# Will this change to a Trainium2 kernel pass its check?

The kernel runs 3 model parts in a row (internvit, dcn, santa) on the 8 cores of one Trainium2 chip. It is written with Tile and Bass and kept as a source tree under src/, which a build step joins into one file. The check builds it, runs it in the instruction-level simulator with the race detector on, and compares the outputs with a reference. The source before the change passes.

## The change

~~~diff
--- a/src/dcn/flow.py
+++ b/src/dcn/flow.py
@@ -1,19 +1,21 @@
 from src import results
 from src.dcn import first, rest
 from src.dcn.norm import Norm
+from src.internvit import back
 def columns(env):
     ring, sb = env.banks.ring("dcn"), env.sb
     first.own_columns(env)
     first.cross(env, ring)
     env.exchange.scatter(sb["dcn_x1r"][:], sb["dcn_x1"][:])
+    back.send_part(env, 1)
     first.deep(env, ring)
     env.exchange.scatter(sb["dcn_hid1r"][:], sb["dcn_hid1"][:])
 def branches(env):
     ring, norm = env.banks.ring("dcn"), Norm(env, env.banks.ring("dcn_small"))
-    env.stream.enter("dcn_cross1", depth=8, behind="third left")
-    env.stream.enter("dcn_deep2", depth=4)
+    env.stream.enter("dcn_cross1", depth=8, behind="third left", upto="sa_wdown_5")
     rest.cross1(env, ring, norm)
     rest.deep2(env, ring, norm)
+    env.stream.enter("dcn_deep2", depth=8, after=["dcn_hid2s"])
     norm.inverse()
     return ring, norm
 def last(env, ring, norm):
--- a/src/internvit/back.py
+++ b/src/internvit/back.py
@@ -21,6 +21,9 @@
         up.gelu(m)
     mlp.down(env, 0, banks[5:] + banks[:5])
     send_part(env, 0)
+    env.exchange.leave()
+    env.order.mark("part0 left", env.exchange.left)
+    env.stream.enter("iv_up1", depth=8, behind="part0 left", upto="sa_wdown_1")
 def second_half(env):
     banks = env.banks.ids("iv_mlp")
     mlp.up(env, 1, banks[1:])
@@ -28,7 +31,6 @@
     finish.total(env, 0, env.banks.ring("iv_small"))
     env.exchange.gather(env.sb["dcn_xT"][:], env.sb["iv_yT0"][:], "R p c t -> S p R c t")
     mlp.down(env, 1, banks)
-    send_part(env, 1)
     warm.keep(env, banks[2], 2, env.sb["iv_hid1_0"][:])
 def finish_second(env):
     finish.total(env, 1, env.banks.ring("y0_1"))
--- a/src/internvit/front.py
+++ b/src/internvit/front.py
@@ -63,10 +63,10 @@
 def send_mix(env, half):
     sb = env.sb
     env.exchange.scatter(sb[f"iv_mixr{half}"][:], sb["iv_mixT"][:, half])
-    if half == 0:
-        env.stream.enter("iv_attend0", depth=8, after=["iv_mixr0"], upto="dcn_wd3_7")
-    else:
-        env.stream.enter("iv_up0", depth=8, after=["iv_h2all0", "iv_mixr1"], upto="sa_wup_7")
+    env.exchange.leave()
+    env.order.mark(f"mix{half} left", env.exchange.left)
+    stage, upto = (("iv_attend0", "sa_wup_1"), ("iv_up0", "sa_wup_12"))[half]
+    env.stream.enter(stage, depth=8, behind=f"mix{half} left", upto=upto)
 def attention(env, units, steps, folds):
     first = Project(env, 0, units)
     steps |= {
--- a/src/santa/flow.py
+++ b/src/santa/flow.py
@@ -19,15 +19,16 @@
             dcn.join(others, chunks, ps)
     y0.turn()
     statistics.variance()
+    statistics.send()
     y0.copy(1)
     y0.turn()
     y0.copy(2)
     results.turn_y1(env)
     y0.turn()
     y0.copy(3)
+    results.clear_y2(env)
     results.send_second_half_of_y0(env)
     y0.store([(results.Y0[1], env.outs[0], CUTS[1])], ["sa_hall"])
-    results.clear_y2(env)
 def perceptron(env):
     sb, banks = env.sb, env.banks.ids("sa_up")
     results.send(env, results.Y1)
--- a/src/santa/norm.py
+++ b/src/santa/norm.py
@@ -29,7 +29,8 @@
             self.nc.tensor.matmul(out, self.weights, self.sb["sa_sq"][:, m, :], start=m == 0, stop=m == HALF - 1)
         for i, ps in enumerate((self.means, self.squares)):
             self.nc.scalar.copy(stats[:, i, :], ps[0:1].rearrange("p s t -> p (s t)"))
-        self.env.exchange.gather(self.sb["sa_statsr"][:], stats[:], "R p k t -> S p R k t")
+    def send(self):
+        self.env.exchange.gather(self.sb["sa_statsr"][:], self.sb["sa_stats"][:], "R p k t -> S p R k t")
 class Spread:
     def __init__(self, env):
         self.env, self.nc, self.sb = env, env.nc, env.sb
--- a/src/schedule.py
+++ b/src/schedule.py
@@ -57,7 +57,7 @@
         front.attention(env, units, steps, folds)
     with meet([sb[n][:] for n in ("iv_h2all1", "iv_recv0")], 2, "second"):
         back.first_half(env)
-    with meet([sb[n][:] for n in ("dcn_xT", "iv_recv1", "dcn_hid1r", "dcn_x1r")], 4, "third"):
+    with meet([sb[n][:] for n in ("dcn_xT", "dcn_x1r", "iv_recv1", "dcn_hid1r")], 4, "third"):
         back.second_half(env)
         dcn_flow.columns(env)
     env.order.mark("third left", env.exchange.left)
~~~

## Review

The diff moves dcn_x1r ahead of iv_recv1 in the third meeting's list in src/schedule.py, and moves results.clear_y2 in src/santa/flow.py. Around that hunk of src/schedule.py: which list of tiles and which count does meet get, and which steps surround the meetings?

~~~text
$ cat -n src/schedule.py | sed -n '1,80p'
1	from contextlib import ExitStack
2	from src import results
3	from src.common import consts, vectors
4	from src.common.arena import Arena
5	from src.common.banks import Banks
6	from src.common.env import Env
7	from src.common.kinds import ENG, PSUM
8	from src.common.tables import LN_EXP
9	from src.dcn import config as dcn_config
10	from src.dcn import first as dcn_first
11	from src.dcn import flow as dcn_flow
12	from src.dcn import plan as dcn_plan
13	from src.dcn import weights as dcn_weights
14	from src.internvit import back, front, qkv
15	from src.internvit import config as iv_config
16	from src.internvit import plan as iv_plan
17	from src.internvit import weights as iv_weights
18	from src.santa import config as sa_config
19	from src.santa import flow as sa_flow
20	from src.santa import plan as sa_plan
21	from src.santa import weights as sa_weights
22	STAGES = ["load", "iv_norm", "iv_values", "iv_attend0", "iv_proj0", "iv_proj1", "iv_up0", "iv_down0"]
23	STAGES += ["iv_up1", "iv_finish0", "iv_down1", "dcn_first", "dcn_cross1", "dcn_deep2", "iv_finish1", "dcn_deep3", "dcn_join"]
24	STAGES += ["sa_norm", "sa_up", "sa_down", "sa_finish"]
25	def run(tc, ins, outs):
26	    with ExitStack() as stack:
27	        pool = stack.enter_context(tc.tile_pool(name="arena", bufs=1))
28	        psum = stack.enter_context(tc.tile_pool(name="banks", bufs=1, space=PSUM))
29	        weights = iv_weights.weights(ins) + dcn_weights.weights(ins) + sa_weights.weights(ins)
30	        bufs = consts.buffers(STAGES[0], STAGES[-1]) + vectors.buffers(STAGES[0], STAGES[-1])
31	        bufs += iv_plan.buffers() + dcn_plan.buffers() + sa_plan.buffers() + results.buffers()
32	        bufs += [b for w in weights for b in w.buffers()]
33	        env = Env(tc, ins, outs, Arena(pool, STAGES, bufs), Banks(psum, iv_plan.BANKS, dcn_plan.BANKS, sa_plan.BANKS))
34	        env.stream.add(iv_weights.first_loads(ins), weights)
35	        stack.enter_context(tc.manual_schedule(engines={ENG.PE, ENG.Activation, ENG.DVE, ENG.Pool, ENG.SP}))
36	        setup(env)
37	        layers(env)
38	def setup(env):
39	    env.tables.use(LN_EXP)
40	    env.rank.on(env.nc.scalar)
41	    env.stream.enter("load", depth=8, upto="dcn_wd2_7")
42	    iv_weights.early_vectors(env)
43	    qkv.prepare(env)
44	    for page, prefix, names in (
45	        (0, "internvit", iv_config.VECTORS),
46	        (0, "dcn", dcn_config.VECTORS),
47	        (1, "dcn", dcn_config.MORE_VECTORS),
48	        (1, "santa", sa_config.VECTORS),
49	    ):
50	        for v in names:
51	            env.vectors.load(page, f"{prefix}_{v}", env.ins[f"{prefix}_{v}"][:], env.nc.gpsimd)
52	def layers(env):
53	    sb, meet = env.sb, env.exchange.open
54	    units, steps = front.keys_and_values(env)
55	    with meet([sb[n][:] for n in ("iv_mixr0", "iv_mixr1", "iv_h2all0")], 3, "first"):
56	        folds = [lambda: dcn_first.fold(env, "dcn_wd1"), lambda: dcn_first.fold(env, "dcn_wc0"), lambda: dcn_first.bias_plus_one(env)]
57	        front.attention(env, units, steps, folds)
58	    with meet([sb[n][:] for n in ("iv_h2all1", "iv_recv0")], 2, "second"):
59	        back.first_half(env)
60	    with meet([sb[n][:] for n in ("dcn_xT", "iv_recv1", "dcn_hid1r", "dcn_x1r")], 4, "third"):
61	        back.second_half(env)
62	        dcn_flow.columns(env)
63	    env.order.mark("third left", env.exchange.left)
64	    with meet([sb[n][:] for n in ("dcn_statsr", "dcn_hid2s", "sa_hall", "sa_statsr", results.Y0[1].name)], 6, "fourth"):
65	        ring, norm = dcn_flow.branches(env)
66	        back.finish_second(env)
67	        sa_flow.tokens(env, norm, *dcn_flow.last(env, ring, norm))
68	    with meet([sb[n][:] for n in (results.Y1.name, "sa_recv0", "sa_recv1", results.Y2[0].name)], 5, "fifth"):
69	        sa_flow.perceptron(env)
~~~

Lines 53-69 show meet is env.exchange.open with a tile list and a count, and line 63 marks exchange.left after the third meeting; how the list is used stays unshown there. The diff calls env.exchange.leave and reads env.exchange.left inside open meetings. How does exchange track transfers, slots and departures?

~~~text
$ cat -n src/common/exchange.py | sed -n '1,80p'
1	from contextlib import contextmanager
2	from src.common.rank import CORES, GROUP
3	from src.common.routes import Route, arms
4	class Exchange:
5	    def __init__(self, tc):
6	        self.tc, self.cc, self.left = tc, None, None
7	    @contextmanager
8	    def open(self, landing, transfers, stream):
9	        with self.tc.collective(replica_groups=GROUP, shared_outs=landing, sems=transfers + 1, stream=stream) as self.cc:
10	            self.used, self.sources, self.counted = 0, [], 0
11	            yield
12	            assert self.used == transfers, (self.used, transfers)
13	            if len(self.sources) > self.counted:
14	                self.leave()
15	    def leave(self):
16	        new, self.counted = self.sources[self.counted :], len(self.sources)
17	        inc = len(new) * self.tc.nc.gpsimd.remote_dma_broadcast_local_sem_inc
18	        self.left = self.cc.wait_inc(self.cc.sems[0], inc, acquire_for_writing=new, block_collective=True)
19	    def next_sem(self):
20	        self.used += 1
21	        return self.cc.sems[self.used]
22	    def _broadcast(self, out, mine, **form):
23	        sem = self.next_sem()
24	        inc = self.cc.remote_dma_broadcast_einops(out, mine, remote_sem=sem, local_sem=self.cc.sems[0], **form)
25	        self.sources.append(mine)
26	        self.cc.wait_inc(sem, inc, acquire=[out])
27	    def gather(self, out, mine, pattern="R p f -> S p R f"):
28	        self._broadcast(out, mine, repeat=pattern)
29	    def scatter(self, out, mine, pattern="R p S f -> S p R f"):
30	        self._broadcast(out, mine, rearrange=pattern)
31	    def swap(self, landing, mine, slots=False, ahead=None):
32	        sem, local = self.next_sem(), self.next_sem() if ahead is True else None
33	        for arm, rank in arms(self.tc):
34	            to, out = Route(arm, rank ^ 1), landing[:, rank % 2, :] if slots else landing
35	            self.cc.remote_dma(out, mine, remote_sem=sem, local_sem=local, pid=to.pid, routing_id=to.routing_id, dma_engine_mask=to.engines)
36	            self.cc.wait_inc(sem, Route(arm, rank, rank ^ 1).engines.bit_count(), acquire=[landing])
37	            if ahead not in (None, True):
38	                left, source = ahead
39	                self.cc.wait_inc(left, to.engines.bit_count(), acquire_for_writing=[source], block_collective=True)
40	        return local, mine
41	    def send_to_zero(self, slots, whole, mine):
42	        sem = self.next_sem()
43	        for arm, rank in arms(self.tc):
44	            to = Route(arm, 0)
45	            if rank:
46	                self.cc.remote_dma(slots[rank], mine, remote_sem=sem, pid=to.pid, routing_id=to.routing_id, dma_engine_mask=to.engines)
47	            else:
48	                arrivals = sum(Route(arm, 0, sender).engines.bit_count() for sender in range(1, CORES))
49	                self.cc.wait_inc(sem, arrivals, acquire=[whole])
~~~

Lines 15-18 and 24-26 answer it: broadcasts share sems[0] as local semaphore, each takes its own remote one, and leave waits for the new sources' increments with block_collective. The semantics of that wait are not in those lines. Where does lib define wait_inc, block_collective and shared_outs?

~~~text
$ grep -rnE 'block_collective|shared_outs|def wait_inc' lib/concourse
(library or docs, not printed)
~~~

The same lines of src/common/exchange.py leave the users of these waits open. The diff adds leave and mark calls and new arguments behind and upto to stream.enter. Where in src are leave, mark, behind, upto and send_part set and used?

~~~text
$ grep -rnE 'exchange\.(leave|left|swap|send_to_zero)|order\.|behind|upto|send_part|clear_y2|statsr|sa_stats|dcn_x1r|iv_recv1' src
src/internvit/front.py:67:        env.stream.enter("iv_attend0", depth=8, after=["iv_mixr0"], upto="dcn_wd3_7")
src/internvit/front.py:69:        env.stream.enter("iv_up0", depth=8, after=["iv_h2all0", "iv_mixr1"], upto="sa_wup_7")
src/internvit/back.py:5:def send_part(env, half):
src/internvit/back.py:23:    send_part(env, 0)
src/internvit/back.py:31:    send_part(env, 1)
src/schedule.py:41:    env.stream.enter("load", depth=8, upto="dcn_wd2_7")
src/schedule.py:60:    with meet([sb[n][:] for n in ("dcn_xT", "iv_recv1", "dcn_hid1r", "dcn_x1r")], 4, "third"):
src/schedule.py:63:    env.order.mark("third left", env.exchange.left)
src/schedule.py:64:    with meet([sb[n][:] for n in ("dcn_statsr", "dcn_hid2s", "sa_hall", "sa_statsr", results.Y0[1].name)], 6, "fourth"):
src/dcn/first.py:25:        env.order.mark(weight, first)
src/dcn/norm.py:48:        return self.env.exchange.swap(sb["dcn_statsr"][:], stats[:], ahead=True)
src/dcn/norm.py:57:        mine, other, scratch = (sb[f"dcn_{n}"][:] for n in ("stats", "statsr", "scratch"))
src/dcn/flow.py:8:    env.exchange.scatter(sb["dcn_x1r"][:], sb["dcn_x1"][:])
src/dcn/flow.py:13:    env.stream.enter("dcn_cross1", depth=8, behind="third left")
src/dcn/plan.py:12:        Buf("dcn_x1r", [128, 8, 256], BF16, "iv_up1", "dcn_cross1"),
src/dcn/plan.py:23:        Buf("dcn_statsr", [128, 2, 128], F32, "dcn_cross1", "sa_norm"),
src/dcn/rest.py:14:    nc.vector.tensor_copy(sb["dcn_x1own"][:].rearrange("p (r j) t -> p r (j t)", j=2), sb["dcn_x1r"][:, ds(at, 4), :])
src/dcn/rest.py:18:            chunk(env, ps[:, m - chunks.start, :], "dcn_wc1", arrived(env, "dcn_x1r"), ["dcn_b_c1"], m)
src/dcn/rest.py:37:    env.exchange.swap(env.sb["dcn_hid2s"][:], hid2, slots=True, ahead=ahead)
src/common/stream.py:30:    def enter(self, stage, depth=1, behind=None, after=(), upto=None):
src/common/stream.py:32:        n = next((i for i, name in enumerate(names) if name == upto or plan.at[plan.born[name]] > plan.at[stage]), len(names))
src/common/stream.py:35:            self.issue([(self.env.sb[name][:], src) for name, src in now], depth, behind, [self.env.sb[n][:] for n in after], f"stream_{now[0][0]}")
src/common/stream.py:36:    def issue(self, loads, depth, behind, after, name):
src/common/stream.py:39:            if behind:
src/common/stream.py:40:                self.env.order.hold(section, behind)
src/common/order.py:9:        self.tc.add_manual_dep(inst, self.marks[name].name, SYNC, reason=f"held behind {name}")
src/results.py:31:def clear_y2(env):
src/results.py:42:    env.exchange.send_to_zero(rows.slots(env), rows.whole(env), rows.mine(env))
src/santa/norm.py:26:        stats = self.sb["sa_stats"]
src/santa/norm.py:32:        self.env.exchange.gather(self.sb["sa_statsr"][:], stats[:], "R p k t -> S p R k t")
src/santa/norm.py:38:        mine, other = (self.sb["sa_statsr"][:, h::2].rearrange("p q k t -> p k q t") for h in (0, 1))
src/santa/flow.py:30:    results.clear_y2(env)
src/santa/plan.py:18:        Buf("sa_stats", [1, 2, 48], F32, "sa_norm", "sa_finish"),
src/santa/plan.py:19:        Buf("sa_statsr", [1, 8, 2, 48], F32, "dcn_cross1", "sa_up"),
src/build.py:187:        order.append(name)
~~~

The greps point to lib/concourse/tile.py lines 727-806, where a block_collective wait runs on Pool and holds later sends of its collective, and they list src/results.py lines 31 and 42. The diff puts clear_y2 ahead of send_second_half_of_y0. What do these two write, and where does the send read from?

~~~text
$ cat -n src/results.py | sed -n '1,65p'
1	from src.common.kinds import ENG
2	from src.common.routes import arms
3	from src.common.rows import PairedRows, Rows, SplitRows
4	from src.common.tokens import CUTS
5	from src.santa.config import PAIR
6	Y0 = (PairedRows("y0_0", 1024), PairedRows("y0_1", 1024))
7	Y1, Y2 = SplitRows("y1", 1024), (Rows("y2", 0, 512), Rows("y2", 64, 512))
8	def buffers():
9	    out = [Y0[0].landing("iv_finish1", "sa_finish"), Y0[1].landing("dcn_cross1", "sa_finish"), Y0[1].own("iv_finish1", "sa_up")]
10	    for rows in (Y1, Y2[0]):
11	        out += [rows.landing("sa_norm", "sa_finish"), rows.own("sa_norm", "sa_finish")]
12	    return out
13	def copy_twice(env, rows, ps, first):
14	    first(rows.mine(env), ps)
15	    env.nc.vector.tensor_copy(rows.slots(env)[0], ps)
16	class FirstHalfOfY0:
17	    def __init__(self, env):
18	        self.env, self.ring, self.turned = env, env.banks.ring("y0_0"), []
19	    def turn(self):
20	        q, xT = len(self.turned), self.env.sb["dcn_xT"]
21	        self.turned.append(Y0[0].turn(self.env, self.ring, [xT[:, 2 * q + d] for d in (0, 1)]))
22	    def copy(self, q):
23	        self.env.nc.scalar.copy(self.env.sb["y0_0"][:, q, :], self.turned[q])
24	    def store(self, others, after):
25	        for _, rank in arms(self.env.tc, (ENG.SP,)):
26	            if rank == 0:
27	                self.env.nc.sync.keepalive_nop([self.env.nc.sync.lower_ap(self.env.sb[n][:]) for n in after])
28	                Y0[0].store(self.env, self.env.outs[0], CUTS[0])
29	                for rows, out, cuts in others:
30	                    rows.store(self.env, out, cuts)
31	def clear_y2(env):
32	    for yT in ("sa_yT0", "sa_yT1"):
33	        env.nc.gpsimd.memset(env.sb[yT][:, :, PAIR:], 0.0)
34	def turn_y1(env):
35	    copy_twice(env, Y1, Y1.turn(env, env.banks.ring("y1"), env.sb["dcn_y1"]), env.nc.scalar.copy)
36	def turn_second_half_of_y0(env):
37	    copy_twice(env, Y0[1], Y0[1].turn(env, env.banks.ring("y0_1"), [env.sb["iv_yT1"]]), env.nc.scalar.copy)
38	def send_second_half_of_y0(env):
39	    env.nc.gpsimd.keepalive_nop([env.nc.gpsimd.lower_ap(env.sb["sa_hall"][:])])
40	    send(env, Y0[1])
41	def send(env, rows):
42	    env.exchange.send_to_zero(rows.slots(env), rows.whole(env), rows.mine(env))
43	def store_y1(env):
44	    for _, rank in arms(env.tc, (ENG.SP,)):
45	        if rank == 0:
46	            Y1.store(env, env.outs[1], CUTS[0])
47	def send_y2(env, half):
48	    rows = Y2[half]
49	    copy_twice(env, rows, rows.turn(env, env.banks.ring("y2"), env.sb[f"sa_yT{half}"]), env.nc.vector.tensor_copy)
50	    send(env, rows)
51	def store_y2(env):
52	    for _, rank in arms(env.tc, (ENG.SP, ENG.Activation)):
53	        for i, rows in enumerate(Y2 if rank == 0 else ()):
54	            rows.store(env, env.outs[2], i, PAIR, (env.nc.sync, env.nc.scalar))
~~~

The src grep points from results.py line 42 to a rows module and from stream.enter to src/common/stream.py lines 30-40, where enter stops at upto or at a weight born after the stage. How does issue order the loads: on which engine, with what held behind a mark?

~~~text
$ cat -n src/common/stream.py | sed -n '1,60p'
1	from collections import Counter
2	from src.common.arena import Buf
3	from src.common.kinds import BF16
4	RING = 8
5	class Weight:
6	    def __init__(self, name, w, need, last, per=1, early="load", folded=None):
7	        self.name, self.w, self.per = name, w, per
8	        self.k, self.n = w.shape
9	        self.early, self.need, self.last, self.folded = early, need, last, folded
10	    def buffers(self):
11	        n, shape, whole = self.k // 128 // self.per, [128, self.per, self.n], (self.last, self.need)
12	        ends = [(self.folded, self.folded) if self.folded and 2 * i >= n else whole for i in range(n)]
13	        return [Buf(f"{self.name}_{i}", shape, BF16, None, *ends[i], self.early) for i in range(n)]
14	    def loads(self):
15	        rows = 128 * self.per
16	        for i in range(self.k // rows):
17	            yield f"{self.name}_{i}", self.w[i * rows : (i + 1) * rows, :].rearrange("(c p) n -> p c n", p=128)
18	class Stream:
19	    def __init__(self, env):
20	        self.env = env
21	        self.sems = [env.tc.alloc_semaphore(f"stream{i}") for i in range(RING)]
22	        self.turn = 0
23	        self.waiting, self.per = [], {}
24	    def add(self, first, weights):
25	        self.per = {w.name: w.per for w in weights}
26	        self.waiting = first + [load for w in weights for load in w.loads()]
27	    def chunk(self, name, c):
28	        per = self.per[name]
29	        return self.env.sb[f"{name}_{c // per}"][:, c % per, :]
30	    def enter(self, stage, depth=1, behind=None, after=(), upto=None):
31	        plan, names = self.env.sb.plan, [name for name, _ in self.waiting]
32	        n = next((i for i, name in enumerate(names) if name == upto or plan.at[plan.born[name]] > plan.at[stage]), len(names))
33	        now, self.waiting = self.waiting[:n], self.waiting[n:]
34	        if now:
35	            self.issue([(self.env.sb[name][:], src) for name, src in now], depth, behind, [self.env.sb[n][:] for n in after], f"stream_{now[0][0]}")
36	    def issue(self, loads, depth, behind, after, name):
37	        nc, counts, flying, done = self.env.nc, Counter(), [], {}
38	        with self.env.tc.tile_critical(name=name, done=done) as section:
39	            if behind:
40	                self.env.order.hold(section, behind)
41	            if after:
42	                nc.sync.keepalive_nop([nc.sync.lower_ap(ap) for ap in after])
43	            for out, src in loads:
44	                if len(flying) >= depth:
45	                    nc.sync.wait_ge(*flying[-depth])
46	                sem = self.sems[self.turn % RING]
47	                self.turn += 1
48	                counts[sem.num] += 16
49	                flying.append((sem, counts[sem.num]))
50	                nc.sync.dma_start(out=out, in_=src).then_inc(sem, 16)
51	                done[flying[-1]] = [out, *after]
52	                after = []
~~~

results.py lines 31-33 show clear_y2 writing sa_yT0 and sa_yT1 from column PAIR on gpsimd; lines 38-42 show Pool waiting on sa_hall, then sending rows.mine of Y0[1]. stream.py lines 30-52 put loads on sync in a critical section. The import on results.py line 3 points to src/common/rows.py. Where do mine, slots and whole lie, and what does store read?

~~~text
$ cat -n src/common/rows.py | sed -n '1,80p'
1	from src.common.arena import Buf
2	from src.common.kinds import BF16, P
3	from src.common.rank import CORES
4	from src.common.transpose import turn
5	def blocks(n):
6	    return [slice(i, min(i + 32, n)) for i in range(0, n, 32)]
7	class Rows:
8	    def __init__(self, name, at, width):
9	        self.name, self.width, self.at = name, width, slice(at, at + 64)
10	    def landing(self, first, last):
11	        return Buf(self.name, [P, CORES, self.width], BF16, first, last)
12	    def own(self, first, last):
13	        return Buf(f"{self.name}_own", [P, self.width], BF16, first, last)
14	    def mine(self, env):
15	        return env.sb[f"{self.name}_own"][self.at, :]
16	    def whole(self, env):
17	        return env.sb[self.name][self.at, :, :]
18	    def slots(self, env):
19	        return [env.sb[self.name][self.at, rank, :] for rank in range(CORES)]
20	    def turn(self, env, ring, src):
21	        chunks = src.shape[1]
22	        ps = ring.next([P, chunks, P], BF16)
23	        for c in range(chunks):
24	            turn(env, ps[self.at, c, :], src[:, c, :])
25	        return ps[self.at].rearrange("p c d -> p (c d)")
26	    def store(self, env, out, piece, n, queues):
27	        cols = out.rearrange("(q i) (h k f) -> k h i q f", i=n, h=2, k=2)[piece]
28	        for i in blocks(n):
29	            for h in (0, 1):
30	                rows = env.sb[self.name][self.at.start + i.start : self.at.start + i.stop, h::2, :]
31	                queues[h % len(queues)].dma_start(out=cols[h][i], in_=rows)
32	class SplitRows:
33	    def __init__(self, name, width):
34	        self.name, self.width = name, width
35	    def landing(self, first, last):
36	        return Buf(self.name, [P, CORES, self.width], BF16, first, last)
37	    def own(self, first, last):
38	        return Buf(f"{self.name}_own", [P, self.width], BF16, first, last)
39	    def mine(self, env):
40	        return env.sb[f"{self.name}_own"][:]
41	    def whole(self, env):
42	        return env.sb[self.name][:]
43	    def slots(self, env):
44	        return [env.sb[self.name][:, rank, :] for rank in range(CORES)]
45	    def turn(self, env, ring, src):
46	        ps = ring.next([P, self.width // P, P], BF16)
47	        for c in range(self.width // P):
48	            turn(env, ps[:, c, :], src[:, c, :])
49	        return ps[:].rearrange("p c d -> p (c d)")
50	    def store(self, env, out, cuts):
51	        for first, n, row in cuts:
52	            to = out[row : row + CORES * n, :].rearrange("(q s i) f -> s i q f", s=2, i=n)
53	            for i in blocks(n):
54	                for s in (0, 1):
55	                    at = 64 * s + first
56	                    rows = env.sb[self.name][at + i.start : at + i.stop, :, :].rearrange("i (q h) f -> i q (h f)", h=2)
57	                    env.nc.sync.dma_start(out=to[s][i], in_=rows)
58	class PairedRows:
59	    def __init__(self, name, width):
60	        self.name, self.width = name, width
61	    def landing(self, first, last):
62	        return Buf(self.name, [P, CORES // 2, self.width], BF16, first, last)
63	    def own(self, first, last):
64	        return Buf(f"{self.name}_own", [P // 2, self.width], BF16, first, last)
65	    def mine(self, env):
66	        return env.sb[f"{self.name}_own"][:]
67	    def whole(self, env):
68	        return env.sb[self.name][:]
69	    def slots(self, env):
70	        return [env.sb[self.name][rank % 2 * 64 : rank % 2 * 64 + 64, rank // 2, :] for rank in range(CORES)]
71	    def turn(self, env, ring, sources):
72	        chunks = self.width // P
73	        ps = ring.next([len(sources) * 64, chunks, P], BF16)
74	        for d, src in enumerate(sources):
75	            for c in range(chunks):
76	                turn(env, ps[64 * d : 64 * d + 64, c, :], src[:, c, :])
77	        return ps[:].rearrange("p c d -> p (c d)")
78	    def store(self, env, out, cuts):
79	        for first, n, row in cuts:
80	            to = out[row : row + CORES * n, :].rearrange("(q d i) f -> d i q f", d=2, i=n)
~~~

results.py lines 8-12 declare buffers with birth and last stages, and stream.py line 32 reads plan.at and plan.born from the arena that src/schedule.py line 33 builds. How does src/common/arena.py place buffers, and what frees the bytes of an earlier tile for the next one?

~~~text
$ cat -n src/common/arena.py | sed -n '1,80p'
1	import random
2	from src.common.kinds import size_of
3	ALIGN = 64
4	SMALL = 2048
5	PROLOGUE = 3
6	LIMIT = 207 * 1024
7	class Buf:
8	    def __init__(self, name, shape, dtype, first, last, need=None, early=None):
9	        self.name, self.shape, self.dtype, self.first, self.last = name, list(shape), dtype, first, last
10	        self.need, self.early = need, early
11	    def bytes(self):
12	        n = size_of(self.dtype)
13	        for d in self.shape[1:]:
14	            n *= d
15	        return -(-n // ALIGN) * ALIGN
16	class Plan:
17	    def __init__(self, bufs, stages, seed):
18	        self.at = {s: i for i, s in enumerate(stages)}
19	        self.stages = stages
20	        self.placed, self.offset, self.born = [], {}, {}
21	        fixed, rng = [b for b in bufs if b.first is not None], random.Random(seed)
22	        rng.shuffle(fixed)
23	        weight = {b.name: b.bytes() * rng.uniform(1, 8) for b in fixed}
24	        fixed.sort(key=lambda b: (self.at[b.last] < PROLOGUE, -weight[b.name]))
25	        fits = all(self.put(b, self.at[b.first]) for b in fixed)
26	        born, self.lateness = 0, 0 if fits else float("inf")
27	        for b in bufs if fits else ():
28	            if b.first is None:
29	                tries = range(max(born, self.at[b.early]), self.at[b.need] + 1)
30	                born = next((s for s in tries if self.put(b, s)), len(stages))
31	                self.lateness += born * b.bytes() if born < len(stages) else float("inf")
32	    def put(self, b, born):
33	        last, n = self.at[b.last], b.bytes()
34	        assert born <= last, b.name
35	        busy = sorted((o, o + m) for o, m, lo, hi in self.placed if lo <= last and born <= hi)
36	        gaps, end = [], 0
37	        for o, e in busy + [(LIMIT, LIMIT)]:
38	            if o - end >= n:
39	                gaps.append((end, o))
40	            end = max(end, e)
41	        if not gaps:
42	            return False
43	        small = n < SMALL and b.first is not None
44	        spot = gaps[-1][1] - n if small else gaps[0][0] if b.first is None else min(gaps, key=lambda g: g[1] - g[0])[0]
45	        self.placed.append((spot, n, born, last))
46	        self.offset[b.name], self.born[b.name] = spot, self.stages[born]
47	        return True
48	def best_plan(bufs, stages, tries=200):
49	    plan = min((Plan(bufs, stages, seed) for seed in range(tries)), key=lambda p: p.lateness)
50	    assert plan.lateness < float("inf"), "arena: no plan fits"
51	    return plan
52	class Arena:
53	    def __init__(self, pool, stages, bufs):
54	        self.pool = pool
55	        self.bufs = {b.name: b for b in bufs}
56	        assert len(self.bufs) == len(bufs), "two buffers of one name"
57	        self.plan = best_plan(bufs, stages)
58	        self.tiles = {}
59	    def __getitem__(self, name):
60	        if name not in self.tiles:
61	            b = self.bufs[name]
62	            self.tiles[name] = self.pool.tile(b.shape, b.dtype, name=name, tag=name, offset=self.plan.offset[name])
63	        return self.tiles[name]
~~~

The src grep shows sa_stats and sa_statsr at src/santa/plan.py lines 18 and 19, and the diff moves both the sa_statsr gather and the clearing of sa_yT0 and sa_yT1. Which stages and bytes does src/santa/plan.py give to sa_yT0, sa_yT1, sa_stats, sa_statsr and sa_hall?

~~~text
$ cat -n src/santa/plan.py | sed -n '1,45p'
1	from src.common.arena import Buf
2	from src.common.kinds import BF16, F32
3	BANKS = {"sa_warm": (7,), "sa_up": (6, 0, 1, 2, 3, 4, 5), "sa_spread": (7,), "sa_down": (0, 1, 2, 3, 4, 5), "sa_small": (6, 7), "sa_total": (6, 7), "y2": (4, 5)}
4	def buffers():
5	    out = [Buf(f"sa_hid_{m}", [128, 192], BF16, "sa_up", "sa_down") for m in range(8)]
6	    out += [Buf(f"sa_pre_{m}", [128, 4, 48], F32, "sa_up", "sa_up") for m in range(8)]
7	    for half in (0, 1):
8	        out += [
9	            Buf(f"sa_part{half}", [128, 8, 4, 48], BF16, "sa_down", "sa_finish"),
10	            Buf(f"sa_recv{half}", [128, 8, 192], BF16, "sa_norm", "sa_finish"),
11	            Buf(f"sa_yT{half}", [128, 4, 64], BF16, "sa_norm", "sa_finish"),
12	        ]
13	    return out + [
14	        Buf("sa_x", [128, 8, 50], BF16, "dcn_deep3", "sa_finish"),
15	        Buf("sa_hall", [128, 8, 8, 50], BF16, "dcn_cross1", "sa_up"),
16	        Buf("sa_c", [128, 8, 48], BF16, "sa_norm", "sa_norm"),
17	        Buf("sa_sq", [128, 8, 48], BF16, "sa_norm", "sa_norm"),
18	        Buf("sa_stats", [1, 2, 48], F32, "sa_norm", "sa_finish"),
19	        Buf("sa_statsr", [1, 8, 2, 48], F32, "dcn_cross1", "sa_up"),
20	        Buf("sa_scratch", [1, 2, 4, 48], F32, "sa_up", "sa_up"),
21	        Buf("sa_rows", [1, 2, 4, 48], F32, "sa_up", "sa_up"),
22	        Buf("sa_rows_parts", [1, 2, 2, 4, 48], BF16, "sa_up", "sa_up"),
23	        Buf("sa_total", [128, 4, 48], F32, "sa_up", "sa_up"),
24	        Buf("sa_inv", [128, 4, 48], F32, "sa_up", "sa_up"),
25	        Buf("sa_coef", [128, 8, 2], F32, "sa_up", "sa_up"),
26	    ]
~~~

Hazards: sa_yT0 over a tile still read (all tiles in the send and store last to sa_up or later); iv_up1 loads over a live tile; part1 leaving late from reused bytes; the sems[0] count; a Pool cycle. The src grep gives send_part at src/internvit/back.py lines 5, 23 and 31. Which tiles does it send, how, and in what order?

~~~text
$ cat -n src/internvit/back.py | sed -n '1,50p'
1	from src.common import warm
2	from src.common.tables import LN_EXP
3	from src.internvit import finish, mlp
4	from src.internvit.front import Project
5	def send_part(env, half):
6	    env.exchange.scatter(env.sb[f"iv_recv{half}"][:], env.sb[f"iv_part{half}"][:].rearrange("p s n t -> p s (n t)"))
7	def first_half(env):
8	    banks = env.banks.ids("iv_mlp")
9	    second, up = Project(env, 1, env.banks.ring("iv_second")), mlp.Up(env, 0, banks)
10	    up.multiply(0, range(0, 4))
11	    second.project(0)
12	    second.project(1)
13	    up.multiply(0, range(4, 8))
14	    second.center()
15	    up.multiply(1, range(0, 5))
16	    second.send()
17	    up.multiply(1, range(5, 8))
18	    for m in range(4):
19	        if m > 1:
20	            up.multiply(m)
21	        up.gelu(m)
22	    mlp.down(env, 0, banks[5:] + banks[:5])
23	    send_part(env, 0)
24	def second_half(env):
25	    banks = env.banks.ids("iv_mlp")
26	    mlp.up(env, 1, banks[1:])
27	    env.tables.use(LN_EXP)
28	    finish.total(env, 0, env.banks.ring("iv_small"))
29	    env.exchange.gather(env.sb["dcn_xT"][:], env.sb["iv_yT0"][:], "R p c t -> S p R c t")
30	    mlp.down(env, 1, banks)
31	    send_part(env, 1)
32	    warm.keep(env, banks[2], 2, env.sb["iv_hid1_0"][:])
33	def finish_second(env):
34	    finish.total(env, 1, env.banks.ring("y0_1"))
~~~

arena.py lines 32-37 let two buffers share bytes when their stage ranges are disjoint, so the stage labels decide the bytes for iv_up1 loads and for the late part1 send. src/schedule.py line 16 imports the internvit plan. Which first and last stages do the buffers and the weights of src carry?

~~~text
$ grep -rnE '(Buf|Weight)\(.*(iv_|dcn_first|dcn_cross1|dcn_join)' src
src/internvit/plan.py:21:        Buf("iv_h", [128, 4, 1024], BF16, "iv_norm", "iv_norm"),
src/internvit/plan.py:22:        Buf("iv_stats", [128, 8, 2, 6], F32, "iv_norm", "iv_norm"),
src/internvit/plan.py:23:        Buf("iv_mv", [128, 8, 2], F32, "iv_norm", "iv_norm"),
src/internvit/plan.py:24:        Buf("iv_rstd", [128, 8, 2], F32, "iv_norm", "iv_norm"),
src/internvit/plan.py:25:        Buf("iv_hT", [128, 8, 1024], BF16, "iv_norm", "iv_values"),
src/internvit/plan.py:26:        Buf("iv_wq", [128, 8, 128], BF16, "load", "iv_norm"),
src/internvit/plan.py:27:        Buf("iv_wk", [128, 8, 128], BF16, "load", "iv_norm"),
src/internvit/plan.py:28:        Buf("iv_wv", [128, 8, 128], BF16, "load", "iv_values"),
src/internvit/plan.py:29:        Buf("iv_rows", [128, 128], BF16, "load", "iv_values"),
src/internvit/plan.py:30:        Buf("iv_early_raw", [128, 16], BF16, "load", "iv_norm"),
src/internvit/plan.py:31:        Buf("iv_early", [128, 16], F32, "load", "iv_norm"),
src/internvit/plan.py:32:        Buf("iv_v", [128, 8, 256], BF16, "load", "iv_proj0"),
src/internvit/plan.py:33:        Buf("iv_mixT", [128, 2, 8, 64], BF16, "iv_attend0", "iv_down0"),
src/internvit/plan.py:34:        Buf("iv_own", [64, 2, 1024], BF16, "load", "iv_proj0"),
src/internvit/plan.py:35:        Buf("iv_lsb_a", [128, 8], F32, "load", "iv_proj1"),
src/internvit/plan.py:36:        Buf("iv_lsb_m", [128, 8], F32, "load", "iv_proj1"),
src/internvit/plan.py:37:        Buf("iv_bm", [128, 8], BF16, "iv_attend0", "iv_proj1"),
src/internvit/plan.py:38:        Buf("iv_bup", [128, 4], F32, "iv_norm", "iv_up1"),
src/internvit/plan.py:40:    out += [Buf("iv_inv", [128, 2, 512], F32, "iv_attend0", "iv_proj0")]
src/internvit/plan.py:41:    out += [Buf(f"iv_pt{i}", [128, 512], BF16, "iv_values", "iv_proj0") for i in range(4)]
src/internvit/plan.py:42:    out += [Buf(f"iv_tops{u}", [128, 4, 2], F32, "load", "iv_proj0") for u in range(4)]
src/internvit/plan.py:43:    out += [Buf(f"iv_x{t}", [128, 1024], BF16, "load", "iv_norm") for t in range(8)]
src/internvit/plan.py:46:            Buf(f"iv_q{h}", [128, 1024], BF16, "load", "iv_proj0"),
src/internvit/plan.py:47:            Buf(f"iv_k{h}", [128, 1024], BF16, "load", "iv_proj0"),
src/internvit/plan.py:48:            Buf(f"iv_max{h}", [128, 4, 65], BF16, "load", "iv_proj0"),
src/internvit/plan.py:62:        out += [Buf(f"iv_hid{b}_{m}", [128, 512], BF16, up[b], down[b]) for b in (0, 1)]
src/internvit/plan.py:65:    out += [Buf("iv_yT0", [128, 8, 64], BF16, "iv_finish0", "dcn_cross1"), Buf("iv_yT1", [128, 8, 64], BF16, "iv_finish1", "dcn_deep3")]
src/internvit/weights.py:11:        Weight("iv_wo", ins["internvit_w_o"], "iv_proj0", "iv_up0"),
src/internvit/weights.py:12:        Weight("iv_wup", ins["internvit_w_up"], "iv_up0", "iv_up1", per=2),
src/internvit/weights.py:13:        Weight("iv_wdown", ins["internvit_w_down"], "iv_down0", "iv_down1"),
src/dcn/plan.py:6:        Buf("dcn_bc0p1", [128, 2], F32, "load", "dcn_first"),
src/dcn/plan.py:7:        Buf("dcn_xT", [128, 8, 8, 64], BF16, "iv_up1", "sa_norm"),
src/dcn/plan.py:8:        Buf("dcn_own", [128, 2, 8, 64], BF16, "dcn_first", "dcn_first"),
src/dcn/plan.py:9:        Buf("dcn_hid1", [128, 8, 256], BF16, "dcn_first", "dcn_cross1"),
src/dcn/plan.py:10:        Buf("dcn_hid1r", [128, 8, 256], BF16, "iv_up1", "dcn_deep2"),
src/dcn/plan.py:11:        Buf("dcn_x1", [128, 8, 256], BF16, "dcn_first", "dcn_cross1"),
src/dcn/plan.py:12:        Buf("dcn_x1r", [128, 8, 256], BF16, "iv_up1", "dcn_cross1"),
src/dcn/plan.py:13:        Buf("dcn_pair", [128, 8, 2, 64], BF16, "dcn_first", "dcn_cross1"),
src/dcn/plan.py:14:        Buf("dcn_x1own", [128, 8, 128], BF16, "dcn_cross1", "dcn_cross1"),
src/dcn/plan.py:15:        Buf("dcn_z", [128, 4, 128], F32, "dcn_cross1", "dcn_cross1"),
(58 lines in all)
~~~

back.py line 6 answers: send_part is a broadcast scatter of iv_part, so leave counts it; the grep stopped at dcn/plan.py line 15 and printed no iv_part or dcn_hid2. iv_part1, sent later, and dcn_hid2 matter, since the memset now precedes the sa_hall nop of results.py line 39. Which stages have they, and which weights follow?

~~~text
$ grep -rnE 'iv_part|iv_\{?.*part|hid2|Weight\(|(up|down) = |(up|down), \w+ = ' src
src/internvit/mlp.py:28:    part, groups = sb[f"iv_part{half}"], []
src/internvit/plan.py:50:    proj, up, down, finish = (("iv_proj0", "iv_proj1"), ("iv_up0", "iv_up1"), ("iv_down0", "iv_down1"), ("iv_finish0", "iv_finish1"))
src/internvit/plan.py:63:    out += halves("iv_part", [128, 8, 8, 64], BF16, down, ("iv_up1", "dcn_cross1"))
src/internvit/weights.py:11:        Weight("iv_wo", ins["internvit_w_o"], "iv_proj0", "iv_up0"),
src/internvit/weights.py:12:        Weight("iv_wup", ins["internvit_w_up"], "iv_up0", "iv_up1", per=2),
src/internvit/weights.py:13:        Weight("iv_wdown", ins["internvit_w_down"], "iv_down0", "iv_down1"),
src/internvit/back.py:6:    env.exchange.scatter(env.sb[f"iv_recv{half}"][:], env.sb[f"iv_part{half}"][:].rearrange("p s n t -> p s (n t)"))
src/internvit/back.py:9:    second, up = Project(env, 1, env.banks.ring("iv_second")), mlp.Up(env, 0, banks)
src/schedule.py:64:    with meet([sb[n][:] for n in ("dcn_statsr", "dcn_hid2s", "sa_hall", "sa_statsr", results.Y0[1].name)], 6, "fourth"):
src/dcn/plan.py:24:        Buf("dcn_hid2", [128, 512], BF16, "dcn_deep2", "sa_norm"),
src/dcn/plan.py:25:        Buf("dcn_hid2s", [128, 2, 512], BF16, "dcn_cross1", "dcn_deep3"),
src/dcn/rest.py:28:    ps, hid2 = ring.next([128, 4, PAIR]), env.sb["dcn_hid2"][:]
src/dcn/rest.py:34:    env.nc.scalar.activation(hid2, ps[:].rearrange("p m t -> p (m t)"), ACT.Relu)
src/dcn/rest.py:36:    env.nc.vector.tensor_copy(env.sb["dcn_hid2s"][:, own, :].rearrange("p o n -> p (o n)"), hid2)
src/dcn/rest.py:37:    env.exchange.swap(env.sb["dcn_hid2s"][:], hid2, slots=True, ahead=ahead)
src/dcn/rest.py:39:    x = [env.sb["dcn_hid2s"][:, c // 4, c % 4 * PAIR : (c % 4 + 1) * PAIR] for c in range(8)]
src/dcn/weights.py:4:    first = [Weight(f"dcn_w{n}", ins[f"dcn_w_{n}"], "dcn_first", "dcn_first", per=4, folded="iv_proj1") for n in FIRST]
src/dcn/weights.py:5:    return first + [Weight(f"dcn_w{n}", ins[f"dcn_w_{n}"], stage, stage, per) for n, stage, per in REST]
src/santa/mlp.py:15:        b_up = self.env.vectors.col("santa_b_up", self.m)
src/santa/weights.py:4:        Weight("sa_wup", ins["santa_w_up"], "sa_up", "sa_up", early="iv_attend0"),
src/santa/weights.py:5:        Weight("sa_wdown", ins["santa_w_down"], "sa_down", "sa_finish", early="iv_down0"),
~~~

The grep answered: iv_part1 lasts to dcn_cross1 and iv_part0 to iv_up1 (src/internvit/plan.py line 63), dcn_hid2 to sa_norm (src/dcn/plan.py line 24), and the weights name their stages. The cumulative count on sems[0], the births of the weights and the stream semaphores stay open. What does the check say of the changed kernel?

## Verdict

1. The change sends part1 between x1 and hid1, adds leaves and marks, splits the weight loads differently and puts clear_y2 ahead of the Y0[1] send.
2. Part1 later: next_sem renumbers the remote semaphores by program order, still four transfers. iv_part1 lasts to dcn_cross1 (internvit/plan.py 63), beyond the leave that closes the third meeting (exchange.py 13-14). Closed.
3. Early loads: iv_part0 lasts to iv_up1, iv_mixT to iv_down0 (plan.py 33). arena.py 35 gives disjoint bytes to overlapping stages, and stream.py 32 stops at later births. Closed for these sources.
4. clear_y2: sa_yT0 and sa_yT1 start at sa_norm (santa/plan.py 11). y0_0, y0_1 and y0_1_own last to sa_up or later (results.py 9), sa_hall to sa_up, dcn_hid2 to sa_norm, so the memset touches none of them, even without the sa_hall nop ahead of it. Closed for them.
5. sa_statsr: send() directly follows variance(), whose last step was the gather; the order is unchanged.
6. Open: each leave counts new sources (exchange.py 16-18); that repeated waits on sems[0] add up was not read, though Pool's blocking wait likely orders them. Also open: a dcn weight born at dcn_deep2 would now load after deep2. The old upto at sa_wup_7 suggests dcn weights load earlier. This weighs most and likely holds.

Forecast: passes.

## The check

~~~text
tile_stack_internvit_dcn_santa.py: 51 modules, 1699 lines
Relative error of output 0 in the simulator: 3.244e-03
Relative error of output 1 in the simulator: 5.148e-03
Relative error of output 2 in the simulator: 5.715e-03
1 passed
~~~

## What the pass rests on

The result shows the changed kernel passing, but not why; the weight births and the sems[0] count were left open. The src grep on the old tree showed no call of exchange.leave from outside, and open calls leave once, at src/common/exchange.py line 14, so the slice in line 16 first meets a counted above 0 with this change. The earlier grep pointed to lib/concourse/tile.py lines 727-806: do repeated waits add up there?

~~~text
$ cat -n lib/concourse/tile.py | sed -n '727,806p'
(library or docs, not printed)
~~~

By its docstring in lib/concourse/tile.py, each wait_inc call declares a gain on its slot, so repeated calls likely add up; with block_collective=True Pool waits on the slot, and the same collective's later sends, signals and waits stay unissued until the count is there. So the slice by counted in src/common/exchange.py line 16 keeps the new leaves to increments that really come. Does the kernel stop when leave counts every source of the meeting again?

src/common/exchange.py line 16 limits each leave to the sources sent since the previous leave. send_mix now calls leave twice within the first meeting, on one local semaphore, and the waits likely add up. With the slice taken away, the second leave announces the mix0 increments again, more than the sends on sems[0] supply. Pool executes that wait, and the count it asks for does not come, so the kernel should deadlock, likely in the run with every core waiting on that semaphore. The guard at the end of open stays as it is.

~~~diff
--- a/src/common/exchange.py
+++ b/src/common/exchange.py
@@ -13,7 +13,7 @@
             if len(self.sources) > self.counted:
                 self.leave()
     def leave(self):
-        new, self.counted = self.sources[self.counted :], len(self.sources)
+        new, self.counted = list(self.sources), len(self.sources)
         inc = len(new) * self.tc.nc.gpsimd.remote_dma_broadcast_local_sem_inc
         self.left = self.cc.wait_inc(self.cc.sems[0], inc, acquire_for_writing=new, block_collective=True)
     def next_sem(self):
~~~

Likely a deadlock: the second leave in the first meeting waits for one broadcast's increments more than were sent, so Pool likely stops in the run, and the message should name a semaphore.

~~~text
tile_stack_internvit_dcn_santa.py: 51 modules, 1699 lines
E   concourse.bass_interp.DeadlockException: Deadlock detected!
Core 1 deadlocked waiting for Sem113 (collective_0_88), sem=48 is_ge 64 in I-29548
Core 1 deadlocked waiting for Sem113 (collective_0_88), sem=48 is_ge 64 in I-29547
Core 1 deadlocked waiting for Sem113 (collective_0_88), sem=48 is_ge 64 in I-29591
Core 1 deadlocked waiting for Sem142 (DMAHOSTGEN1_88), sem=0 is_ge 16 in I-29584
Core 1 deadlocked waiting for Sem101 (groups_made), sem=8 is_ge 9 in I-29586
(cores stuck: [0, 1, 2, 3, 4, 5, 6, 7]; every core's waits and its program are in check.log)
1 failed
~~~

## Why

The runs bear out one mechanism: in src/common/exchange.py, line 16 slices the sources by counted, so a second leave in one meeting announces just the sends since the first. send_mix now calls leave for both halves, inside the first meeting, which has three transfers. With the slice removed, the run deadlocked on collective_0_88, at 48 against 64; this fits three sends of 16 where four were announced, mix0 counted twice, though the message does not name the meeting. The runs do not isolate the other parts: the later send of iv_part1, the moved clear_y2 and the split weight loads were not tried separately. In these runs, the kernels whose leaves counted each broadcast source of a meeting once passed, and the one whose second leave counted sources again deadlocked.

Read before the verdict: src/schedule.py:1-80, src/common/exchange.py:1-80, src/results.py:1-65, src/common/stream.py:1-60, src/common/rows.py:1-80, src/common/arena.py:1-80, src/santa/plan.py:1-45, src/internvit/back.py:1-50.
